# Will this change to a Trainium2 kernel pass its check?

The kernel runs 3 model parts in a row (llama1b, internvit, internlm) on the 8 cores of one Trainium2 chip. It is written with Tile and Bass and kept as a source tree under src/, which a build step joins into one file. The check builds it, runs it in the instruction-level simulator with the race detector on, and compares the outputs with a reference. The source before the change passes.

## The change

~~~diff
--- /dev/null
+++ b/src/common/count.py
@@ -0,0 +1,12 @@
+class Count:
+    def __init__(self, tc, name):
+        self.sem, self.n, self.seen = tc.alloc_semaphore(name), 0, {}
+    def step(self, inst):
+        inst.then_inc(self.sem, 1)
+        self.n += 1
+        return self.n
+    def wait(self, engine, n):
+        if n > self.seen.get(id(engine), 0):
+            engine.wait_ge(self.sem, n)
+            self.seen[id(engine)] = n
+
--- /dev/null
+++ b/src/common/gated.py
@@ -0,0 +1,36 @@
+from src.common.count import Count
+from src.common.kinds import F32, FN, OP, P
+class Gated:
+    def __init__(self, ctx, key, n, slots=2):
+        tile = ctx.arena.tile
+        self.ctx, self.nc, self.n, self.slots = ctx, ctx.nc, n, slots
+        self.filled, self.dve, self.act, self.pool = (Count(ctx.tc, key + e) for e in ("_pe", "_dve", "_act", "_pool"))
+        self.g, self.s, self.sr = ([tile(f"{key}.{x}", [P, n], F32) for _ in range(slots)] for x in ("g", "s", "sr"))
+        self.free = {}
+    def ready(self, bank):
+        self.dve.wait(self.nc.tensor, self.free.get(id(bank), 0))
+    def evacuate(self, units, r_of, out_of):
+        nc = self.nc
+        for i, gate, at, _, _ in units:
+            k = i % self.slots
+            self.filled.wait(nc.vector, at)
+            self.act.wait(nc.vector, i - self.slots + 1)
+            self.free[id(gate)] = scaled = self.dve.step(nc.vector.tensor_tensor(self.g[k][:], gate[:, : self.n], r_of(i), OP.mult))
+            self.dve.wait(nc.scalar, scaled)
+            self.pool.wait(nc.scalar, i - self.slots + 1)
+            self.act.step(nc.scalar.activation(self.s[k][:], self.g[k][:], FN.Silu))
+            self.act.wait(nc.gpsimd, i + 1)
+            self.dve.wait(nc.gpsimd, self.free.get(("sr", k), 0))
+            self.pool.step(nc.gpsimd.tensor_tensor(self.sr[k][:], self.s[k][:], r_of(i), OP.mult))
+        for i, _, _, up, at in units:
+            k = i % self.slots
+            self.filled.wait(nc.vector, at)
+            self.pool.wait(nc.vector, i + 1)
+            self.free[id(up)] = self.free["sr", k] = self.dve.step(nc.vector.tensor_tensor(out_of(i), self.sr[k][:], up[:, : self.n], OP.mult))
+    def finished(self, pe_tiles, dve_tiles):
+        done = {(self.filled.sem, n): tiles for n, tiles in pe_tiles}
+        done[self.dve.sem, self.dve.n] = [*dve_tiles, *self.sr]
+        done[self.act.sem, self.act.n] = self.g
+        done[self.pool.sem, self.pool.n] = self.s
+        return done
+
--- a/src/llama1b/mlp.py
+++ b/src/llama1b/mlp.py
@@ -1,4 +1,5 @@
-from src.common.kinds import BF16, F32, FN, OP, P
+from src.common.gated import Gated
+from src.common.kinds import BF16, F32, P, PE
 from src.common.matmul import accumulate
 from src.common.tokens import OWN
 from src.llama1b.config import CHUNKS, CT, DT, FT, HALF, QT, T
@@ -6,36 +7,41 @@
     nc, arena = ctx.nc, ctx.arena
     hid = arena.tile("l.hid", [P, FT, T], BF16)
     r = rall[:].rearrange("p s t -> p (s t)")
-    for f in range(0, FT, 2):
-        if f % 4 == 0:
-            w = {(name, k): ctx.stream.take(f"l.{name}{f // 4}{k}") for k in range(2) for name in ("gate", "up")}
-        units = [(name, i) for i in range(2) for name in ("gate", "up")]
-        banks = {u: [arena.bank("l.ffn", [P, HALF], F32) for _ in range(2)] for u in units}
-        def fill(unit, ks, f=f):
-            name, i = unit
+    landed = nc.vector.tensor_copy(arena.tile("l.mark", [P, 1], F32)[:], rall[:, 0, :1])
+    ctx.stream.hold("l.up01", landed)
+    ctx.stream.fetch("m.down3")
+    w = {(name, i, k): ctx.stream.take(f"l.{name}{i}{k}") for i in range(2) for k in range(2) for name in ("gate", "up")}
+    banks = [arena.bank("l.ffn", [P, HALF], F32) for _ in range(8)]
+    pipe = Gated(ctx, "l", HALF)
+    done = {}
+    with ctx.tc.tile_critical(sync_engine=PE, name="llama_hidden", done=done):
+        for f in range(0, FT, 2):
+            group(pipe, f, w, hall, hid, r, banks)
+        half = pipe.filled.n // 2
+        tiles = lambda i: [w[key] for key in w if key[1] == i]
+        done.update(pipe.finished([(half, tiles(0)), (2 * half, [*tiles(1), *hall])], [hid, rall, *banks]))
+    ctx.stream.fetch("m.gate01")
+    return hid
+def group(pipe, f, w, hall, hid, r, banks):
+    nc, units = pipe.nc, [(name, i) for i in range(2) for name in ("gate", "up")]
+    counts = {}
+    for ks in [range(c * CT, (c + 1) * CT) for c in range(CHUNKS)] if f == 0 else [range(DT)]:
+        for u, (name, i) in enumerate(units):
+            pair = banks[2 * u : 2 * u + 2]
             for k in ks:
-                for half in range(2):
+                for half, bank in enumerate(pair):
+                    if k == 0:
+                        pipe.ready(bank)
+                    cols = slice((f % 4 + i) * P, (f % 4 + i + 1) * P)
                     moving = hall[k // CT][:, 4 * half : 4 * half + 4, k % CT, :]
-                    nc.tensor.matmul(banks[unit][half][:, :HALF], w[name, k // 8][:, k % 8, (f % 4 + i) * P : (f % 4 + i + 1) * P], moving, start=k == 0, stop=k == DT - 1)
-        for ks in [range(c * CT, (c + 1) * CT) for c in range(CHUNKS)] if f == 0 else [range(DT)]:
-            for unit in units:
-                fill(unit, ks)
-                if ks[-1] == DT - 1 and unit[0] == "up":
-                    last = evacuate(ctx, hid, f + unit[1], banks["gate", unit[1]], banks[unit], r)
-        if f == 0:
-            ctx.stream.hold("l.up01", last)
-            ctx.stream.fetch("m.gate01")
-    return hid
-def evacuate(ctx, hid, f, gate, up, r):
-    nc, tile = ctx.nc, ctx.arena.tile
-    for half in range(2):
-        cols = slice(half * HALF, (half + 1) * HALF)
-        g, s, sr = (tile("l." + n, [P, HALF], F32) for n in ("g", "s", "sr"))
-        scaled = nc.vector.tensor_tensor(g[:], gate[half][:, :HALF], r[:, cols], OP.mult)
-        nc.scalar.activation(s[:], g[:], FN.Silu)
-        nc.gpsimd.tensor_tensor(sr[:], s[:], r[:, cols], OP.mult)
-        nc.vector.tensor_tensor(hid[:, f, cols], sr[:], up[half][:, :HALF], OP.mult)
-    return scaled
+                    last = nc.tensor.matmul(bank[:, :HALF], w[name, f // 4, k // 8][:, k % 8, cols], moving, start=k == 0, stop=k == DT - 1)
+                    if k == DT - 1:
+                        counts[name, i, half] = pipe.filled.step(last)
+            if ks[-1] == DT - 1 and name == "up":
+                at = lambda half: (banks[4 * i + half], counts["gate", i, half], banks[4 * i + 2 + half], counts["up", i, half])
+                half_cols = lambda n: slice(n % 2 * HALF, (n % 2 + 1) * HALF)
+                pairs = [(2 * (f + i) + half, *at(half)) for half in range(2)]
+                pipe.evacuate(pairs, lambda n: r[:, half_cols(n)], lambda n: hid[:, n // 2, half_cols(n)])
 def down(ctx, hid, quarter, part):
     nc = ctx.nc
     w = ctx.stream.take(f"l.down{quarter}")
--- a/src/llama1b/plan.py
+++ b/src/llama1b/plan.py
@@ -53,6 +53,7 @@
     Region("l.hall", 2 * CT * T, "l.own", "l.ffn", CHUNKS),
     Region("l.r1", 4 * OWN, "l.own", "l.ffn"),
     Region("l.rall", 4 * T, "l.own", "l.ffn"),
+    Region("l.mark", 4, "l.ffn", "l.ffn"),
     Region("l.g", 4 * HALF, "l.ffn", "l.ffn", 2),
     Region("l.s", 4 * HALF, "l.ffn", "l.ffn", 2),
     Region("l.sr", 4 * HALF, "l.ffn", "l.ffn", 2),
~~~

## Review

The diff moves the hidden part of the MLP in src/llama1b/mlp.py into one critical block and changes the ctx.stream.hold and ctx.stream.fetch calls around it. The first question, from the diff hunk of that file: what do the lines around the hunk look like?

~~~text
$ cat -n src/llama1b/mlp.py | sed -n '1,75p'
1	from src.common.kinds import BF16, F32, FN, OP, P
2	from src.common.matmul import accumulate
3	from src.common.tokens import OWN
4	from src.llama1b.config import CHUNKS, CT, DT, FT, HALF, QT, T
5	def hidden(ctx, hall, rall):
6	    nc, arena = ctx.nc, ctx.arena
7	    hid = arena.tile("l.hid", [P, FT, T], BF16)
8	    r = rall[:].rearrange("p s t -> p (s t)")
9	    for f in range(0, FT, 2):
10	        if f % 4 == 0:
11	            w = {(name, k): ctx.stream.take(f"l.{name}{f // 4}{k}") for k in range(2) for name in ("gate", "up")}
12	        units = [(name, i) for i in range(2) for name in ("gate", "up")]
13	        banks = {u: [arena.bank("l.ffn", [P, HALF], F32) for _ in range(2)] for u in units}
14	        def fill(unit, ks, f=f):
15	            name, i = unit
16	            for k in ks:
17	                for half in range(2):
18	                    moving = hall[k // CT][:, 4 * half : 4 * half + 4, k % CT, :]
19	                    nc.tensor.matmul(banks[unit][half][:, :HALF], w[name, k // 8][:, k % 8, (f % 4 + i) * P : (f % 4 + i + 1) * P], moving, start=k == 0, stop=k == DT - 1)
20	        for ks in [range(c * CT, (c + 1) * CT) for c in range(CHUNKS)] if f == 0 else [range(DT)]:
21	            for unit in units:
22	                fill(unit, ks)
23	                if ks[-1] == DT - 1 and unit[0] == "up":
24	                    last = evacuate(ctx, hid, f + unit[1], banks["gate", unit[1]], banks[unit], r)
25	        if f == 0:
26	            ctx.stream.hold("l.up01", last)
27	            ctx.stream.fetch("m.gate01")
28	    return hid
29	def evacuate(ctx, hid, f, gate, up, r):
30	    nc, tile = ctx.nc, ctx.arena.tile
31	    for half in range(2):
32	        cols = slice(half * HALF, (half + 1) * HALF)
33	        g, s, sr = (tile("l." + n, [P, HALF], F32) for n in ("g", "s", "sr"))
34	        scaled = nc.vector.tensor_tensor(g[:], gate[half][:, :HALF], r[:, cols], OP.mult)
35	        nc.scalar.activation(s[:], g[:], FN.Silu)
36	        nc.gpsimd.tensor_tensor(sr[:], s[:], r[:, cols], OP.mult)
37	        nc.vector.tensor_tensor(hid[:, f, cols], sr[:], up[half][:, :HALF], OP.mult)
38	    return scaled
39	def down(ctx, hid, quarter, part):
40	    nc = ctx.nc
41	    w = ctx.stream.take(f"l.down{quarter}")
42	    for d in range(QT):
43	        for half in range(2):
44	            bank = ctx.arena.bank("l.down", [P, HALF], F32)
45	            cols = slice(half * HALF, (half + 1) * HALF)
46	            accumulate(nc, bank[:, :HALF], ((w[:, f, d * P : (d + 1) * P], hid[:, f, cols]) for f in range(FT)))
47	            src = bank[:, :HALF].rearrange("p (s t) -> p s t", s=4)
48	            (nc.scalar.copy if half else nc.vector.tensor_copy)(part[:, 4 * half : 4 * half + 4, d, :], src)
49	            yield
~~~

The diff calls ctx.stream.hold, ctx.stream.fetch and ctx.stream.take with the names l.up01, m.down3, m.gate01 and l.down. The question for this look over src/: where are these defined, and which other lines call them or use a critical block or a hand-made semaphore?

~~~text
$ grep -rnE 'stream|\.hold\(|\.fetch\(|def (take|hold|fetch)|tile_critical|alloc_semaphore' src
src/internvit/stages.py:24:        ctx.stream.hold("m.gate01", next(project))
src/internvit/stages.py:25:        ctx.stream.fetch("m.up11")
src/internvit/stages.py:39:        warm.up(ctx, "v.warm", ctx.stream.peek("v.down")[:, 0, :512], 20)
src/internvit/stages.py:48:        self.down = down = mlp.Down(ctx, ctx.stream.take("v.down"), self.xd)
src/internvit/plan.py:5:from src.common.stream import Load, row_tiles
src/internvit/own.py:14:    w = [ctx.stream.take(f"v.o{i}") for i in range(2)]
src/internvit/prepare.py:9:        self.w_qkv = ctx.stream.take("v.qkv")
src/internvit/prepare.py:19:        self.w_up = ctx.stream.take("v.up")
src/schedule.py:9:from src.common.stream import SLOT, SLOTS, Stream
src/schedule.py:28:    ctx.stream = Stream(ctx, chain(LLAMA1B.loads(ins), INTERNLM.ahead(ins), INTERNVIT.loads(ins), INTERNLM.loads(ins)))
src/internlm/mlp.py:29:            w = [ctx.stream.take(f"m.{name}{i}{k}") for k in range(2)]
src/internlm/mlp.py:49:        w = ctx.stream.take(f"m.down{2 * half + i}")
src/internlm/plan.py:4:from src.common.stream import block
src/common/rank0.py:27:def collect(ctx, names, tokens, d, stream):
src/common/rank0.py:29:    with ctx.tc.collective(replica_groups=GROUP, shared_outs=[t[:, :] for t in every], sems=len(names), stream=stream, alternate_barrier_sems=True) as cc:
src/common/ctx.py:10:    stream: object = None
src/common/output.py:11:def deliver(ctx, name, out, src, runs, stream="out"):
src/common/output.py:13:    with rank0.collect(ctx, [name], tokens, d, stream) as c:
src/common/stream.py:16:        self.sems = [ctx.tc.alloc_semaphore(f"weights{i}") for i in range(SLOTS)]
src/common/stream.py:20:            return self.ctx.arena.tile(load.region, [P, a * b], BF16), self.ctx.tc.alloc_semaphore("weights_" + load.name)
src/common/stream.py:31:        with self.ctx.tc.tile_critical(name="load_" + load.name.replace(".", "_"), done={(sem, DONE * len(on_sp)): [slot]}) as section:
src/common/stream.py:42:    def fetch(self, name):
src/common/stream.py:45:    def hold(self, until, inst):
src/common/stream.py:46:        self.fetch(until)
src/common/stream.py:50:    def take(self, name):
src/common/stream.py:51:        self.fetch(name)
src/common/exchange.py:24:    def block(self, outs, ins=(), sems=1, stream=None):
src/common/exchange.py:25:        with self.tc.collective(replica_groups=GROUP, shared_outs=list(outs), shared_ins=list(ins), sems=sems, stream=stream) as cc:
src/common/exchange.py:39:    def reduce(self, out, src, stream=None, **kw):
src/common/exchange.py:40:        with self.block([out], [src], stream=stream) as b:
src/llama1b/mlp.py:11:            w = {(name, k): ctx.stream.take(f"l.{name}{f // 4}{k}") for k in range(2) for name in ("gate", "up")}
src/llama1b/mlp.py:26:            ctx.stream.hold("l.up01", last)
src/llama1b/mlp.py:27:            ctx.stream.fetch("m.gate01")
src/llama1b/mlp.py:41:    w = ctx.stream.take(f"l.down{quarter}")
src/llama1b/front.py:17:        self.w = self.w if self.w is not None else self.ctx.stream.take("l.qkv")
src/llama1b/plan.py:4:from src.common.stream import Load, block, row_tiles
src/llama1b/own.py:16:            slots[at] = ctx.stream.take(f"l.o{at[0]}{at[1]}")
src/llama1b/attend.py:13:        ctx.stream.fetch("l.qkv")
src/llama1b/attend.py:20:            self.ctx.stream.fetch(f"l.o{i - 3}1")
src/llama1b/attend.py:23:        self.ctx.stream.fetch("l.up01")
~~~

The grep put fetch, hold and take in src/common/stream.py, lines 42 to 51, with one semaphore per slot at line 16 and a critical block per load at line 31. The question, from that: in which order do loads go out, which slot does each use, and what does hold attach?

~~~text
$ cat -n src/common/stream.py | sed -n '1,75p'
1	from dataclasses import dataclass
2	from src.common.kinds import BF16, P
3	from src.common.order import behind
4	SLOT = 8192
5	SLOTS = 12
6	DONE = 16
7	@dataclass(frozen=True)
8	class Load:
9	    name: str
10	    parts: list
11	    beside: bool = False
12	    region: str | None = None
13	class Stream:
14	    def __init__(self, ctx, loads):
15	        self.ctx, self.todo, self.here, self.begun, self.gate, self.turn = ctx, list(loads), {}, set(), None, 0
16	        self.sems = [ctx.tc.alloc_semaphore(f"weights{i}") for i in range(SLOTS)]
17	    def _slot(self, load):
18	        if load.region:
19	            a, b = self._shape(load)
20	            return self.ctx.arena.tile(load.region, [P, a * b], BF16), self.ctx.tc.alloc_semaphore("weights_" + load.name)
21	        self.turn += 1
22	        return self.ctx.arena.ring("weights", [P, SLOT // 2], BF16, SLOTS), self.sems[(self.turn - 1) % SLOTS]
23	    def _shape(self, load):
24	        return load.parts[0][0].shape[1], max(at + src.shape[2] for src, at in load.parts)
25	    def _start(self):
26	        load, nc = self.todo.pop(0), self.ctx.nc
27	        a, b = self._shape(load)
28	        slot, sem = self._slot(load)
29	        view = slot[:, : a * b].rearrange("p (a b) -> p a b", a=a)
30	        on_sp = load.parts[:1] if load.beside else load.parts
31	        with self.ctx.tc.tile_critical(name="load_" + load.name.replace(".", "_"), done={(sem, DONE * len(on_sp)): [slot]}) as section:
32	            for src, at in on_sp:
33	                nc.sync.dma_start(out=view[:, :, at : at + src.shape[2]], in_=src).then_inc(sem, DONE)
34	        if self.gate is not None:
35	            behind(self.ctx.tc, section, self.gate, "weights behind an exchange")
36	            self.gate = None
37	        for k in (slice(0, a // 2), slice(a // 2, a)):
38	            for src, at in load.parts[len(on_sp) :]:
39	                nc.gpsimd.dma_start(out=view[:, k, at : at + src.shape[2]], in_=src[:, k, :])
40	        self.here[load.name] = view
41	        self.begun.add(load.name)
42	    def fetch(self, name):
43	        while name not in self.begun:
44	            self._start()
45	    def hold(self, until, inst):
46	        self.fetch(until)
47	        self.gate = inst
48	    def peek(self, name):
49	        return self.here[name]
50	    def take(self, name):
51	        self.fetch(name)
52	        return self.here.pop(name)
53	def row_tiles(w, first=0, count=None):
54	    v = w.rearrange("(t p) n -> p t n", p=P)
55	    return v if count is None else v[:, :, first : first + count]
56	def block(name, w, col, k, region=None):
57	    return Load(name, [(row_tiles(w, 512 * col, 512)[:, 8 * k : 8 * k + 8, :], 0)], region=region)
~~~

The grep put the load list of this model at src/llama1b/plan.py, next to the Region rows that the diff extends with l.mark. The question for this look: what is the list of loads with their regions, and where does l.mark lie against the other regions?

~~~text
$ cat -n src/llama1b/plan.py | sed -n '1,80p'
1	from src.common.arena import Region
2	from src.common.kinds import MESH
3	from src.common.plan import Plan
4	from src.common.stream import Load, block, row_tiles
5	from src.common.tokens import OWN
6	from src.llama1b.config import CHUNKS, CT, D, DT, FT, HALF, HIDDEN, QT, T, TILES
7	SHARDS = {
8	    "llama1b_w_q": (None, MESH),
9	    "llama1b_w_k": (None, MESH),
10	    "llama1b_w_v": (None, MESH),
11	    "llama1b_w_gate": (None, MESH),
12	    "llama1b_w_up": (None, MESH),
13	    "llama1b_w_down": (MESH, None),
14	}
15	VECTORS = ["llama1b_g_m"]
16	def loads(ins):
17	    w = lambda name: ins["llama1b_" + name]
18	    yield Load("l.qkv", [(row_tiles(w("w_q")), 0), (row_tiles(w("w_k")), 256), (row_tiles(w("w_v")), 320)], beside=True, region="l.wqkv")
19	    for i in range(D // 512):
20	        yield from (block(f"l.o{i}{k}", w("w_o"), i, k) for k in range(2))
21	    for i in range(HIDDEN // 512):
22	        yield from (block(f"l.{name}{i}{k}", w("w_" + name), i, k) for k in range(2) for name in ("gate", "up"))
23	    for i in range(D // 512):
24	        yield block(f"l.down{i}", w("w_down"), i, 0)
25	REGIONS = [
26	    Region("l.wqkv", 2 * DT * 384, "start", "l.qkv"),
27	    Region("l.x", 2 * D, "start", "l.qkv", 3),
28	    Region("l.xsq", 2 * D, "start", "l.qkv"),
29	    Region("l.ss", 4, "start", "l.qkv", 2),
30	    Region("l.r", 4, "start", "l.qkv", TILES),
31	    Region("l.xT", 2 * D, "start", "l.qkv", 2),
32	    Region("l.angles", 2 * TILES * 96, "start", "l.qkv"),
33	    Region("l.rows", 2 * 384, "l.qkv", "l.qkv", 2),
34	    Region("l.ra", 2 * 320, "l.qkv", "l.qkv", 2),
35	    Region("l.rb", 2 * 320, "l.qkv", "l.qkv", 2),
36	    Region("l.qk", 2 * 320, "l.qkv", "l.qkv", 2),
37	    Region("l.q", 2 * 512, "start", "l.qkv", 2),
38	    Region("l.k", 2 * T, "start", "l.qkv"),
39	    Region("l.k0", 2 * T, "start", "l.qkv"),
40	    Region("l.v", 2 * 128 * TILES, "start", "l.qkv"),
41	    Region("l.m", 2 * 8, "l.qkv", "l.qkv", 2),
42	    Region("l.mm", 2 * 4, "l.qkv", "l.qkv", 2),
43	    Region("l.p", 2 * 512, "l.qkv", "l.qkv", 3),
44	    Region("l.ls", 4 * 512, "l.qkv", "l.qkv", 2),
45	    Region("l.rs", 4 * 512, "l.qkv", "l.qkv", 2),
46	    Region("l.mix", 2 * 8 * 192, "start", "l.own"),
47	    Region("l.mixes", 2 * 8 * 192, "start", "l.own"),
48	    Region("l.xo", 2 * D, "start", "l.qkv"),
49	    Region("l.xoT", 2 * DT * OWN, "l.qkv", "l.own"),
50	    Region("l.x1", 4 * DT * OWN, "l.own", "v.own"),
51	    Region("l.sq", 2 * DT * OWN, "l.own", "l.own"),
52	    Region("l.h", 2 * CT * OWN, "l.own", "l.ffn", CHUNKS),
53	    Region("l.hall", 2 * CT * T, "l.own", "l.ffn", CHUNKS),
54	    Region("l.r1", 4 * OWN, "l.own", "l.ffn"),
55	    Region("l.rall", 4 * T, "l.own", "l.ffn"),
56	    Region("l.g", 4 * HALF, "l.ffn", "l.ffn", 2),
57	    Region("l.s", 4 * HALF, "l.ffn", "l.ffn", 2),
58	    Region("l.sr", 4 * HALF, "l.ffn", "l.ffn", 2),
59	    Region("l.hid", 2 * FT * T, "l.ffn", "l.down"),
60	    Region("l.part", 2 * QT * T, "l.down", "l.down", 2),
61	    Region("l.got", 2 * QT * T, "l.down", "l.down", 2),
62	    Region("l.gotlate", 2 * QT * T, "l.down", "v.qkv", 2),
63	    Region("l.y", 2 * DT * OWN, "l.down", "v.down"),
64	    Region("l.yrow", D, "v.qkv", "v.down", 2),
65	]
66	BANKS = {
67	    "l.turn": (0, 1, 1),
68	    "l.row": (0, 1, 1),
69	    "l.proj": (1, 1, 1),
70	    "l.arrive": (1, 1, 1),
71	    "l.mixed": (2, 2, 1),
72	    "l.max": (4, 2, 1),
73	    "l.scores": (6, 2, 1),
74	    "l.own": (0, 4, 1),
75	    "l.n.sum": (4, 1, 1),
76	    "l.ffn": (0, 8, 1),
77	    "l.down": (0, 5, 1),
78	    "l.total": (5, 1, 1),
79	    "l.total_late": (3, 1, 1),
80	    "l.yturn": (3, 1, 1),
~~~

The grep showed the stream built at src/schedule.py line 28 from the loads of LLAMA1B, INTERNLM.ahead, INTERNVIT and INTERNLM. The question for this look: in which order are the parts run around the hidden function?

~~~text
$ cat -n src/schedule.py | sed -n '1,80p'
1	from itertools import chain
2	from src.common import consts, tables, vectors
3	from src.common.arena import Arena
4	from src.common.consts import Consts
5	from src.common.ctx import Ctx
6	from src.common.exchange import Exchange
7	from src.common.kinds import ACT, DVE, PE, POOL, SP
8	from src.common.order import run, steps
9	from src.common.stream import SLOT, SLOTS, Stream
10	from src.common.vectors import Vectors
11	from src.internlm import stages as internlm
12	from src.internlm.plan import PLAN as INTERNLM
13	from src.internvit import own as vit_own
14	from src.internvit.plan import PLAN as INTERNVIT
15	from src.internvit.stages import Vit
16	from src.llama1b import stages as llama1b
17	from src.llama1b.plan import PLAN as LLAMA1B
18	STAGES = "start l.qkv l.own l.ffn l.down v.qkv v.own v.ffn v.down m.ffn m.down end".split()
19	PLANS = [LLAMA1B, INTERNVIT, INTERNLM]
20	def shards():
21	    return {name: spec for plan in PLANS for name, spec in plan.shards.items()}
22	def services(tc, stack, ins, outs):
23	    regions = consts.regions("start", "end") + vectors.regions("vec", "start", "l.qkv", "end") + vectors.regions("first", "start", "start", "l.qkv")
24	    regions += list(chain(*(p.regions for p in PLANS)))
25	    banks = {"vec": (2, 1, 1)} | {k: v for p in PLANS for k, v in p.banks.items()}
26	    ctx = Ctx(tc, ins, outs)
27	    ctx.arena = Arena(tc, stack, regions, banks, STAGES, low=SLOT * SLOTS)
28	    ctx.stream = Stream(ctx, chain(LLAMA1B.loads(ins), INTERNLM.ahead(ins), INTERNVIT.loads(ins), INTERNLM.loads(ins)))
29	    ctx.exchange = Exchange(tc)
30	    ctx.pid = tc.nc.sync.partition_id()
31	    return ctx
32	def hand_over(ctx, leave, vit):
33	    tables.exp(ctx.nc)
34	    vit.prep.qkv()
35	    vit.enter(leave.y)
36	    with ctx.exchange.block([*leave.outs(), *(t[:] for t in vit.hall)], sems=6) as block:
37	        run(leave.quarter(0))
38	        leave.send(block, 0)
39	        second = leave.quarter(1)
40	        steps(second, 6)
41	        leave.add(0)
42	        steps(second, 1)
43	        vit.norm.mean(vit.x, 0)
44	        run(second)
45	        leave.send(block, 1)
46	        third, fourth = leave.quarter(2), leave.quarter(3)
47	        steps(third, 6)
48	        leave.add(1)
49	        steps(third, 1)
50	        vit.norm.mean(vit.x, 1)
51	        vit.norm.center(vit.x)
52	        run(third)
53	        steps(fourth, 1)
54	        vit.norm.spread()
55	        vit_own.send(ctx, block, vit.norm, vit.hall)
56	        leave.send(block, 2)
57	        run(fourth)
58	        leave.send(block, 3)
59	def run_all(tc, stack, ins, outs):
60	    ctx = services(tc, stack, ins, outs)
61	    nc = tc.nc
62	    with tc.manual_schedule(engines={PE, ACT, DVE, POOL, SP}):
63	        tables.exp(nc)
64	        first = Vectors(ctx, "first", ["llama1b_g_a"], nc.scalar)
65	        first.load()
66	        ctx.consts = Consts(ctx)
67	        ctx.vectors = Vectors(ctx, "vec", list(chain(*(p.vectors for p in PLANS))), nc.sync)
68	        attend = llama1b.begin(ctx, first)
69	        leave = llama1b.run(ctx, attend)
70	        vit = Vit(ctx)
71	        hand_over(ctx, leave, vit)
72	        vit.attend(lambda: leave.deliver(0), [lambda: leave.add(2), lambda: leave.add(3)])
73	        store = leave.deliver(1)
74	        vit.project()
75	        vit.hidden()
76	        store(vit.landed)
77	        every = internlm.inputs_tile(ctx)
78	        own = vit.seen(every)
79	        internlm.finish(ctx, internlm.hidden(ctx, every, [vit.finish, vit.deliver]), own)
~~~

The reads gave the chain order, twelve slots (stream.py line 5), a gate used up by the next load (lines 34 to 36), and l.mark inside stage l.ffn by the diff. The ahead loads of INTERNLM stand in src/internlm/plan.py, which imports block at line 4. The question: which loads stand in ahead, and in which order come m.gate01 and m.down3?

~~~text
$ cat -n src/internlm/plan.py | sed -n '1,50p'
1	from src.common.arena import Region
2	from src.common.kinds import MESH
3	from src.common.plan import Plan
4	from src.common.stream import block
5	from src.internlm.config import D, DT, FT, HALF_DT, HIDDEN, OWN, T
6	SHARDS = {"internlm_w_gate": (None, MESH), "internlm_w_up": (None, MESH), "internlm_w_down": (MESH, None)}
7	VECTORS = ["internlm_g_m"]
8	def loads(ins):
9	    w = lambda name: ins["internlm_w_" + name]
10	    for i in range(HIDDEN // 512):
11	        yield from (block(f"m.{name}{i}{k}", w(name), i, k) for k in range(2) for name in ("gate", "up"))
12	def ahead(ins):
13	    yield from (block(f"m.down{i}", ins["internlm_w_down"], i, 0, region="m.wdown") for i in range(D // 512))
14	REGIONS = [
15	    Region("m.wdown", 2 * FT * 512, "l.ffn", "m.down", 4),
16	    Region("m.y", 2 * HALF_DT * T, "v.down", "m.ffn"),
17	    Region("m.h", 2 * DT * T, "m.ffn", "m.ffn"),
18	    Region("m.sq", 2 * HALF_DT * T, "m.ffn", "m.ffn"),
19	    Region("m.r", 4 * T, "m.ffn", "m.ffn"),
20	    Region("m.g", 4 * 4 * T, "m.ffn", "m.ffn", 2),
21	    Region("m.s", 4 * 4 * T, "m.ffn", "m.ffn", 2),
22	    Region("m.sr", 4 * 4 * T, "m.ffn", "m.ffn", 2),
23	    Region("m.hid", 2 * FT * T, "m.ffn", "m.down"),
24	    Region("m.part", 2 * HALF_DT * T, "m.down", "m.down", 2),
25	    Region("m.got", 2 * HALF_DT * T, "m.down", "m.down", 2),
26	    Region("m.out", 2 * HALF_DT * OWN, "m.down", "m.down", 2),
27	    Region("m.row", D, "m.down", "m.down", 2),
28	]
29	BANKS = {"m.sum": (6, 1, 1), "m.ffn": (0, 4, 1), "m.down": (4, 2, 1), "m.total": (0, 2, 1), "m.turn": (6, 2, 1)}
30	PLAN = Plan(SHARDS, VECTORS, loads, REGIONS, BANKS, ahead)
~~~

The chain at src/schedule.py line 28 takes INTERNVIT.loads after ahead, and the slot of a load depends on its region argument (stream.py line 18). The question for this look over src/: how do internvit and the configs define the loads, their regions, and the constants HIDDEN, D, CHUNKS, CT, HALF?

~~~text
$ grep -rnE 'Load\(|block\(f|def ahead|def loads|^(T|D|DT|FT|QT|CT|HALF|HIDDEN|CHUNKS|P|OWN|FF|TILES)\b.*=|region=|Region\("(v\.w|m\.w|v\.d|m\.d|v\.up|m\.)' src
src/internvit/config.py:1:T, D, HD, EPS = 640, 1024, 64, 1e-6
src/internvit/config.py:4:TILES = T // 128
src/internvit/config.py:5:DT = D // 128
src/internvit/config.py:6:CT = DT // 2
src/internvit/config.py:7:FT = 512 // 128
src/internvit/config.py:8:HALF = T // 2
src/internvit/plan.py:12:def loads(ins):
src/internvit/plan.py:14:    yield Load("v.qkv", [(row_tiles(w(f"w_{name}")), 128 * i) for i, name in enumerate("qkv")])
src/internvit/plan.py:16:        yield Load(f"v.o{i}", [(row_tiles(w("w_o"), 512 * i, 512), 0)])
src/internvit/plan.py:17:    yield Load("v.up", [(row_tiles(w("w_up")), 0)])
src/internvit/plan.py:18:    yield Load("v.down", [(row_tiles(w("w_down")), 0)])
src/internlm/config.py:1:T, D, EPS = 96, 2048, 1e-6
src/internlm/config.py:2:OWN = T // 8
src/internlm/config.py:4:DT = D // 128
src/internlm/config.py:5:HIDDEN = 1024
src/internlm/config.py:6:FT = HIDDEN // 128
src/internlm/plan.py:8:def loads(ins):
src/internlm/plan.py:11:        yield from (block(f"m.{name}{i}{k}", w(name), i, k) for k in range(2) for name in ("gate", "up"))
src/internlm/plan.py:12:def ahead(ins):
src/internlm/plan.py:13:    yield from (block(f"m.down{i}", ins["internlm_w_down"], i, 0, region="m.wdown") for i in range(D // 512))
src/internlm/plan.py:15:    Region("m.wdown", 2 * FT * 512, "l.ffn", "m.down", 4),
src/internlm/plan.py:16:    Region("m.y", 2 * HALF_DT * T, "v.down", "m.ffn"),
src/internlm/plan.py:17:    Region("m.h", 2 * DT * T, "m.ffn", "m.ffn"),
src/internlm/plan.py:18:    Region("m.sq", 2 * HALF_DT * T, "m.ffn", "m.ffn"),
src/internlm/plan.py:19:    Region("m.r", 4 * T, "m.ffn", "m.ffn"),
src/internlm/plan.py:20:    Region("m.g", 4 * 4 * T, "m.ffn", "m.ffn", 2),
src/internlm/plan.py:21:    Region("m.s", 4 * 4 * T, "m.ffn", "m.ffn", 2),
src/internlm/plan.py:22:    Region("m.sr", 4 * 4 * T, "m.ffn", "m.ffn", 2),
src/internlm/plan.py:23:    Region("m.hid", 2 * FT * T, "m.ffn", "m.down"),
src/internlm/plan.py:24:    Region("m.part", 2 * HALF_DT * T, "m.down", "m.down", 2),
src/internlm/plan.py:25:    Region("m.got", 2 * HALF_DT * T, "m.down", "m.down", 2),
src/internlm/plan.py:26:    Region("m.out", 2 * HALF_DT * OWN, "m.down", "m.down", 2),
src/internlm/plan.py:27:    Region("m.row", D, "m.down", "m.down", 2),
src/common/tokens.py:3:OWN = FIRST + SEEN + REST
src/common/stream.py:56:def block(name, w, col, k, region=None):
src/common/stream.py:57:    return Load(name, [(row_tiles(w, 512 * col, 512)[:, 8 * k : 8 * k + 8, :], 0)], region=region)
src/common/kinds.py:5:P = 128
src/llama1b/config.py:1:T, D, HD, EPS = 768, 2048, 64, 1e-6
src/llama1b/config.py:4:TILES = T // 128
src/llama1b/config.py:5:DT = D // 128
(53 lines in all)
~~~

Placement of regions and of the ring comes from Arena, imported at src/schedule.py line 3 and built at line 27. The question for this look in src/common/arena.py: how are regions given addresses, and does adding the l.mark region move others?

~~~text
$ cat -n src/common/arena.py | sed -n '1,80p'
1	from dataclasses import dataclass
2	from math import prod
3	from concourse import bass
4	from src.common.kinds import BANK, SIZE
5	SBUF_BYTES = 207 * 1024
6	ALIGN = 64
7	@dataclass(frozen=True)
8	class Region:
9	    name: str
10	    bytes: int
11	    first: str
12	    last: str
13	    slots: int = 1
14	    @property
15	    def whole(self):
16	        return -(-self.bytes // ALIGN) * ALIGN * self.slots
17	def place(regions, stages, low):
18	    when = {r.name: (stages.index(r.first), stages.index(r.last)) for r in regions}
19	    meet = lambda a, b: when[a][0] <= when[b][1] and when[b][0] <= when[a][1]
20	    span = lambda r: when[r.name][1] - when[r.name][0]
21	    orders = (lambda r: (when[r.name][0], -r.whole), lambda r: (-span(r), -r.whole), lambda r: (-r.whole * (span(r) + 1), r.name))
22	    def fill(order):
23	        at = {}
24	        for r in sorted(regions, key=order):
25	            spot = low
26	            for a, b in sorted((at[q.name], at[q.name] + q.whole) for q in regions if q.name in at and meet(q.name, r.name)):
27	                if spot + r.whole <= a:
28	                    break
29	                spot = max(spot, b)
30	            at[r.name] = spot
31	        return max(at[r.name] + r.whole for r in regions), at
32	    need, at = min((fill(order) for order in orders), key=lambda x: x[0])
33	    assert need <= SBUF_BYTES, f"{need} bytes a partition of {SBUF_BYTES}"
34	    return at
35	class Arena:
36	    def __init__(self, tc, stack, regions, banks, stages, low):
37	        self.sbuf = stack.enter_context(tc.tile_pool(name="sbuf", bufs=1))
38	        self.psum = stack.enter_context(tc.tile_pool(name="psum", bufs=1, space=bass.MemoryType.PSUM))
39	        self.regions = {r.name: r for r in regions}
40	        self.at = place(regions, stages, low)
41	        self.banks = banks
42	        self.low = low
43	    def tile(self, name, shape, dtype):
44	        r = self.regions[name]
45	        assert prod(shape[1:]) * SIZE[dtype] <= r.bytes, f"{name}: {shape}"
46	        return self.sbuf.tile(list(shape), dtype, tag=name, name=name.replace(".", "_"), bufs=r.slots, offset=self.at[name])
47	    def ring(self, name, shape, dtype, slots):
48	        assert prod(shape[1:]) * SIZE[dtype] * slots <= self.low
49	        return self.sbuf.tile(list(shape), dtype, tag=name, name=name, bufs=slots, offset=0)
50	    def bank(self, name, shape, dtype):
51	        first, slots, wide = self.banks[name]
52	        assert prod(shape[1:]) * SIZE[dtype] <= BANK * wide and first + slots * wide <= 8, name
53	        padded = [shape[0], BANK * wide // SIZE[dtype]]
54	        t = self.psum.tile(padded, dtype, tag=name, name=name.replace(".", "_"), bufs=slots, offset=first * BANK)
55	        return t
~~~

Arena puts regions first-fit per stage and rings at offset 0, so l.mark takes its own 64 bytes in l.ffn or the build asserts at 207 * 1024; the ring order puts l.gate10 after l.up01. The entry waits, done, the arrival of hall and the released slots are open. The question, from the critical block in the diff: where does lib define it and its sync_engine?

~~~text
$ grep -rnE 'tile_critical|sync_engine' lib/concourse
(library or docs, not printed)
~~~

The grep pointed to lib/concourse/tile_rust.pyi, where tile_critical is declared at line 849 with its sync_engine argument. The question for this look: what does its text say on the wait at entry for the sync engine and for the other engines, and on how done releases each tile?

~~~text
$ cat -n lib/concourse/tile_rust.pyi | sed -n '845,924p'
(library or docs, not printed)
~~~

On tile_critical those lines gave the signature alone: sync_engine, and done as a dict from (semaphore, int) to a list of AP, with no word on the entry wait or on release. The question for this look over docs/: what do the pages say on tile_critical, its sync_engine, and done=, for engines other than the sync engine?

~~~text
$ grep -rnE 'sync_engine|tile_critical|done=' docs
(library or docs, not printed)
~~~

The grep pointed to docs/trainium-docs/programming-models/02-tile.md, lines 118 to 160: Tile adds no waits between the instructions of the body, and counts in done= start at the section's entry, so weights semaphores can be shared. The remaining question for these lines: with done=, what does each engine wait for at entry or first use, and what must the listed counts cover?

~~~text
$ cat -n docs/trainium-docs/programming-models/02-tile.md | sed -n '116,178p'
(library or docs, not printed)
~~~

Lines 153 to 176 answer the question: with done=, Tile orders a body instruction behind what earlier code did with the tensors that the instruction accesses, and it holds later code that depends on what the body did with a listed tile until that tile's value is reached; the order of the body's instructions against each other is the kernel's. The hand-made counts cover the body. Left open: src/llama1b/stages.py, src/common/order.py, and whether done= takes the rearranged weight views. Does the check bear out this reading?

## Verdict

1. The change puts the hidden MLP into one done= section with four counts, moves the loads to m.down3 ahead of it behind a copy of rall, and m.gate01 after it. Before, Tile ordered each access; now Gated does inside the body, Tile at its edges (02-tile.md 153).
2. Banks: ready makes PE wait for the DVE count stored for that bank; DVE waits for the PE count of each bank. Indices 4i+half and 4i+2+half match the unit order. Closed.
3. g, s, sr, two slots: DVE waits act i-1, ACT waits pool i-1, GpSimd waits act i+1 and the stored DVE count. Each wait names an earlier step, so no cycle. Closed.
4. Weights, the heaviest risk: 8 PE steps per f pair, 4 pairs with FT likely 8, give 32; half = 16 follows f = 0 and 2, the last use of block 0. v.qkv, ring turn 20, takes slot 8 of l.gate00 (turn 8) and waits for 16. Closed, if done= takes the views; likely.
5. rall is also read by GpSimd, but the last DVE step waits for the last GpSimd step. Closed.
6. SP: l.gate10 waits for the rall copy, traced earlier; m.gate01 follows the section. No wait points forward in the lines read; the caller in stages.py is unread, so open, likely harmless.
7. Memory: place separates l.mark; its size is 64 bytes. The sum over all regions was not made; likely fits.

Forecast: passes.

## The check

~~~text
tile_stack_llama1b_internvit_internlm.py: 45 modules, 1629 lines
Relative error of output 0 in the simulator: 4.260e-03
Relative error of output 1 in the simulator: 5.329e-03
Relative error of output 2 in the simulator: 6.621e-03
1 passed
~~~

## What the pass rests on

The check answered the question: it passed with relative errors 4.260e-03, 5.329e-03 and 6.621e-03, which does not show why. The eight banks now serve four groups inside one section, where Tile adds no waits between the body's instructions. The question for this run: is the wait of PE in ready, in src/common/gated.py, what keeps the matmuls off a bank that DVE still reads?

Gated.ready makes PE wait, before the first matmul into a bank, for the DVE count stored in free for that bank. The banks are taken once and reused for f = 2, 4 and 6, and Tile adds no waits between the instructions of the section's body. In the hidden section no other wait on PE follows from DVE in src/common/gated.py and the group function. Without this wait, the start=True matmul of a later group can overwrite a gate or up bank while the DVE tensor_tensor of the group before reads it, so the race detector should report it.

~~~diff
--- a/src/common/gated.py
+++ b/src/common/gated.py
@@ -8,7 +8,7 @@
         self.g, self.s, self.sr = ([tile(f"{key}.{x}", [P, n], F32) for _ in range(slots)] for x in ("g", "s", "sr"))
         self.free = {}
     def ready(self, bank):
-        self.dve.wait(self.nc.tensor, self.free.get(id(bank), 0))
+        pass
     def evacuate(self, units, r_of, out_of):
         nc = self.nc
         for i, gate, at, _, _ in units:
~~~

Data race: the race detector likely raises RaceCondition on an l_ffn PSUM bank, between a PE matmul of the group f = 2 and a DVE tensor_tensor read from the group f = 0.

~~~text
tile_stack_llama1b_internvit_internlm.py: 45 modules, 1629 lines
E   concourse.bass_interp.WorkerRaceCondition: Worker process crashed during simulation: 1 (exit code 1), 2 (exit code 1), 3 (exit code 1), 4 (exit code 1), 5 (exit code 1), 6 (exit code 1), 7 (exit code 1), 8 (exit code 1)
E   Worker 1 raised bass_rust.PsumBankConflict: PSUM bank conflict (core 0): PE WRITE(l_ffn_1409) and the earlier DVE READ(l_ffn_1409) both use PSUM bank 0, partitions 0-31, and nothing orders them: the earlier instruction is DVE instruction #130 and engine PE is only synchronized with DVE instructions through #128. Two engines may not access one 2048-byte PSUM bank within the same 32-partition quadrant at the same time, reads included and whether or not their bytes overlap (here partitions 0-127 on DVE and 0-127 on PE): the bank is one single-ported RAM per partition and the hardware does not arbitrate. On trn2 the NEFF runs to completion and NRT reports TRAINIUM_NC_ERROR_TYPE_PSUM_COLLISION (NRT_EXEC_COMPLETED_WITH_ERR, code 1004), a colliding read can return corrupted data and a colliding Activation or DVE write is mostly dropped; measured for every pairing of a PE write, an Activation read or write and a DVE read or write in one block, clean across quadrants and across banks. Order the two with a semaphore wait, or put them on different banks. (neuron-cc's scheduler fences such p
E   Prior Instruction I-1538 : DVE TensorTensor wait:S[l_pe]>=1 out=[dt.float32@l_g_1417_set:[[384, 128], [1, 384]]] in=[dt.float32@l_ffn_1409_set:[[512, 128], [1, 384]], dt.float32@l_rall_1042_set:[[768, 128], [1, 384]]] op=AluOpType.mult  update:S[l_dve]++1 layer=timed_kernel
E   Current Instruction I-1595 :  PE Matmult out=[dt.float32@l_ffn_1409_set:[[512, 128], [1, 384]]] in=[dt.bfloat16@l_hall_1037_set:[[3072, 128], [384, 4], [1, 96]], dt.bfloat16@weights_228_set+256:[[4096, 128], [1, 128]]] start_tensor_calc=True stop_tensor_calc=False tile_size=(128, 128) tile_position=(0, 0)  layer=timed_kernel
E   Prior READ AP: PhysicalAccessPattern(ap=[[512, 128], [1, 384]], offset=0, dtype=dt.float32, dynamic_ap_info=None, memref='l_ffn_1409', memsetref='l_ffn_1409_set', shape_register=None, bass_ap=None)
E   Current WRITE AP: PhysicalAccessPattern(ap=[[512, 128], [1, 384]], offset=0, dtype=dt.float32, dynamic_ap_info=None, memref='l_ffn_1409', memsetref='l_ffn_1409_set', shape_register=None, bass_ap=None)
E   Prior Instruction Traceback:
E     File "test_sim_stack_llama1b_internvit_internlm.py", line 1161, in test_tile_stack_llama1b_internvit_internlm
E       _rtest()
E     File "test_sim_stack_llama1b_internvit_internlm.py", line 867, in test_tile_stack_llama1b_internvit_internlm
E       _ret = tile_stack_llama1b_internvit_internlm_kernel(tc, ins, outs)
E     File "src/main.py:7, in tile_stack_llama1b_internvit_internlm_kernel
E       schedule__run_all(tc, stack, ins, outs)
E     File "src/schedule.py:69, in schedule__run_all
E       leave = llama1b_stages__run(ctx, attend)
E     File "src/llama1b/stages.py:6, in llama1b_stages__run
E       return llama1b_leave__Leave(ctx, x1, llama1b_mlp__hidden(ctx, hall, rall))
E     File "src/llama1b/mlp.py:19, in llama1b_mlp__hidden
E       llama1b_mlp__group(pipe, f, w, hall, hid, r, banks)
E     File "src/llama1b/mlp.py:44, in llama1b_mlp__group
E       pipe.evacuate(pairs, lambda n: r[:, half_cols(n)], lambda n: hid[:, n // 2, half_cols(n)])
E     File "src/common/gated.py:18, in evacuate
E       self.free[id(gate)] = scaled = self.dve.step(nc.vector.tensor_tensor(self.g[k][:], gate[:, : self.n], r_of(i), common_kinds__OP.mult))
E   Current Instruction Traceback:
E     File "test_sim_stack_llama1b_internvit_internlm.py", line 1161, in test_tile_stack_llama1b_internvit_internlm
E       _rtest()
E     File "test_sim_stack_llama1b_internvit_internlm.py", line 867, in test_tile_stack_llama1b_internvit_internlm
E       _ret = tile_stack_llama1b_internvit_internlm_kernel(tc, ins, outs)
E     File "src/main.py:7, in tile_stack_llama1b_internvit_internlm_kernel
E       schedule__run_all(tc, stack, ins, outs)
E     File "src/schedule.py:69, in schedule__run_all
E       leave = llama1b_stages__run(ctx, attend)
E     File "src/llama1b/stages.py:6, in llama1b_stages__run
E       return llama1b_leave__Leave(ctx, x1, llama1b_mlp__hidden(ctx, hall, rall))
E     File "src/llama1b/mlp.py:19, in llama1b_mlp__hidden
E       llama1b_mlp__group(pipe, f, w, hall, hid, r, banks)
E     File "src/llama1b/mlp.py:37, in llama1b_mlp__group
E       last = nc.tensor.matmul(bank[:, :llama1b_config__HALF], w[name, f // 4, k // 8][:, k % 8, cols], moving, start=k == 0, stop=k == llama1b_config__DT - 1)
E   (The other workers' errors are in this exception's `raised`, and on stderr.)
1 failed
~~~

## Why

In the changed kernel, src/llama1b/mlp.py takes the eight l.ffn banks once, and the groups f = 2, 4 and 6 reuse them inside one critical section. Before such a group's first matmul into a bank, Gated.ready in src/common/gated.py orders PE, through the l_dve semaphore, after the DVE read stored for that bank. With that wait alone replaced by pass, the check failed with PsumBankConflict: a PE matmul wrote PSUM bank 0, and nothing ordered it after the DVE read at gated.py line 18. The runs do not isolate the waits for g, s and sr, the done= counts or the order of the loads.

In these runs, reuse of an l.ffn bank held with PE's write ordered after DVE's read, and failed with that order removed.

Read before the verdict: src/llama1b/mlp.py:1-75, src/common/stream.py:1-75, src/llama1b/plan.py:1-80, src/schedule.py:1-80, src/internlm/plan.py:1-50, src/common/arena.py:1-80, lib/concourse/tile_rust.pyi:845-924, docs/trainium-docs/programming-models/02-tile.md:116-178.
